# Will this change to a Trainium2 kernel pass its check?

The kernel runs 3 model parts in a row (gptneo, yuan, nllbd) on the 8 cores of one Trainium2 chip. It is written with Tile and Bass and kept as a source tree under src/, which a build step joins into one file. The check builds it, runs it in the instruction-level simulator with the race detector on, and compares the outputs with a reference. The source before the change passes.

## The change

~~~diff
--- a/src/gptneo/norm.py
+++ b/src/gptneo/norm.py
@@ -1,4 +1,4 @@
-from src.common import flip
+from src.common import flip, vectors
 from src.common.norm import row_stats
 from src.common.types import ALU
 from src.common.vectors import ROWS, first
@@ -10,8 +10,9 @@
     row_stats(core, mem["g_x"], 2048, 1e-5, small[:, 0:24], small[:, 24:26], small[:, 26:28], "g_norm", 0)
     dve.wait_ge(sem["g_norm"], 4)
     dve.tensor_scalar(xn, mem["g_x"], small[:, 24:25], small[:, 27:28], ALU.subtract, ALU.mult).then_inc(sem["g_xn"], 1)
+    vectors.turn(core)
     pe.wait_ge(sem["g_xn"], 1)
-    for eng in (pe, act, dve):
+    for eng in (act, dve):
         eng.wait_ge(sem["vec"], 3)
     gain, bias = (mem["vec"][:, first(ROWS, n) :][:, 0:16] for n in ("gptneo_g_m", "gptneo_b_m"))
     flip.blocks(core, xn, mem["g_hT"], gain, bias, "g_tp", "g_hTa", "g_hTv")
--- a/src/main.py
+++ b/src/main.py
@@ -15,12 +15,10 @@
     nc = tc.nc
     core = Core(tc, ins, schedule.SEMS)
     mem = core.mem
-    with tc.tile_critical(name="front"):
-        schedule.front(core)
     with exchange.opened(core, schedule.SLOTS) as cc:
         core.open(cc, schedule.SLOTS)
-        with tc.tile_critical(name="rest"):
-            schedule.rest(core)
+        with tc.tile_critical(name="stack"):
+            schedule.run(core)
     nc.sync.dma_start(outs[0][:, :], mem["y0"].rearrange("p r f -> p (r f)"))
     for c in range(2):
         half = outs[1][:, 1024 * c : 1024 * c + 1024].rearrange("p (r f) -> p r f", r=8)
--- a/src/nllbd/plan.py
+++ b/src/nllbd/plan.py
@@ -1,19 +1,21 @@
+from src.common.exchange import ARRIVED
 SEMS = ["n_rows", "n_rowe", "n_mem", "n_meme", "n_pay", "n_payt", "n_paye", "n_payc", "n_stat", "n_u", "n_post"]
 SEMS += ["n_flip", "n_flipe", "n_sc", "n_max", "n_exp", "n_prob", "n_pt", "n_pte", "n_mix", "n_mixe", "n_x", "n_xc", "n_xs"]
 SEMS += ["n_ht", "n_hid", "n_dn", "n_dna", "n_dnv", "n_y2", "n_y2e"]
 SITES = ("a", "c", "m")
 SLOTS = [f"n_pay_{s}" for s in SITES] + ["n_mix_a", "n_mix_c", "n_parts", "n_y2_all"]
-W_QKV, W_O, W_CK, W_CV, MEM, W_CQ, W_CO, W_UP, W_DOWN = 29, 32, 33, 34, 35, 36, 37, 38, 39
+W_QKV, W_O, W_CQ, MEM, W_CK, W_CV, W_CO, W_UP, W_DOWN = 29, 32, 33, 34, 35, 36, 37, 38, 39
 WIDTH = {"a": 384, "c": 128, "m": 512}
 COL = {"a": 0, "c": 384, "m": 512}
 BIAS = {"a": "nllbd_b_q", "c": "nllbd_b_cq", "m": "nllbd_b_up"}
 def stream(core):
     mem, ins = core.mem, core.ins
     by_row = lambda n: ins["nllbd_" + n][:, :].rearrange("(r p) n -> p r n", p=128)
-    done = [("y_proj", 2)]
-    loads = [(mem["n_w_qkv"][:, :, 128 * i : 128 * i + 128], by_row("w_" + n), done) for i, n in enumerate("qkv")]
-    loads += [(mem["n_w_" + n], by_row("w_" + n), done) for n in ("o", "ck", "cv")]
-    loads += [(mem["n_mem"], ins["nllbd_mem"][:, :].rearrange("(c p) d -> p c d", p=128), [("y_sc", 32)])]
-    loads += [(mem["n_w_" + n], by_row("w_" + n), done) for n in ("cq", "co")]
-    return loads + [(mem["n_w_" + n], by_row("w_" + n), [("y_sc", 32)]) for n in ("up", "down")]
+    after = lambda slot: [(slot, ARRIVED)]
+    loads = [(mem["n_w_qkv"][:, :, 128 * i : 128 * i + 128], by_row("w_" + n), after("y_mix1")) for i, n in enumerate("qkv")]
+    loads += [(mem["n_w_" + n], by_row("w_" + n), after("n_pay_a")) for n in ("o", "cq")]
+    loads += [(mem["n_mem"], ins["nllbd_mem"][:, :].rearrange("(c p) d -> p c d", p=128), after("n_pay_a"))]
+    loads += [(mem["n_w_" + n], by_row("w_" + n), after("n_pay_a")) for n in ("ck", "cv")]
+    loads += [(mem["n_w_" + n], by_row("w_" + n), after("n_pay_c")) for n in ("co", "up")]
+    return loads + [(mem["n_w_down"], by_row("w_down"), after("n_pay_m"))]
 
--- a/src/schedule.py
+++ b/src/schedule.py
@@ -8,17 +8,15 @@
 from src.yuan import plan as yuan
 SEMS = consts.NAMES + stream.RING_NAMES + vectors.NAMES + gptneo.SEMS + yuan.SEMS + nllbd.SEMS
 SLOTS = exchange.SLOTS + gptneo.SLOTS + yuan.SLOTS + nllbd.SLOTS
-def front(core):
+def run(core):
     gptneo.load_input(core)
     vectors.load(core)
-    stream.issue(core, gptneo.stream(core)[: gptneo.DOWN], 0)
+    loads = gptneo.stream(core)
+    stream.issue(core, loads, 0)
+    stream.issue(core, loads + yuan.stream(core, core.nc.sync.partition_id()) + nllbd.stream(core), len(loads))
     consts.build(core)
-    vectors.turn(core)
+    pid = core.nc.gpsimd.partition_id()
     norm.run(core)
-def rest(core):
-    pid = core.nc.gpsimd.partition_id()
-    loads = gptneo.stream(core) + yuan.stream(core, core.nc.sync.partition_id()) + nllbd.stream(core)
-    stream.issue(core, loads, gptneo.DOWN)
     gptneo.own_input(core, pid)
     vectors.own_gains(core, pid)
     consts.build_late(core)
--- a/src/yuan/plan.py
+++ b/src/yuan/plan.py
@@ -1,4 +1,5 @@
 import concourse.bass as bass
+from src.common.exchange import ARRIVED
 SEMS = ["y_kt", "y_kta", "y_ktv", "y_norm", "y_tp", "y_hTa", "y_hTv", "y_proj", "y_rot", "y_qkv", "y_q", "y_qe", "y_sn", "y_sc"]
 SEMS += ["y_qx", "y_soft", "y_exp", "y_pn", "y_mx", "y_mix", "y_out", "y_y1", "y_res"]
 SLOTS = ["y_mix0", "y_mix1", "y_y1_all"]
@@ -19,5 +20,6 @@
     for c in range(2):
         cols = ins["yuan_w_o"][:, bass.ds(pid * 128 + 1024 * c, 128)].rearrange("(k p) n -> p k n", p=128)
         w_o.append((mem["y_w_o"][:, :, c, :], cols, [("y_proj", 2)]))
+    w[0][2].append(("g_y0_all", ARRIVED))
     return k[:2] + w + k[2:] + v[:4] + w_o + v[4:]
 
~~~

## Review

The diff moves vectors.turn(core) into src/gptneo/norm.py, placed before pe.wait_ge of g_xn, and removes pe from the engines that wait for vec at 3. Which engine does vectors.turn use, what does it wait for, and which counts of vec does it make?

~~~text
$ cat -n src/common/vectors.py | sed -n '1,70p'
1	import concourse.bass as bass
2	NAMES = ["vrow", "brow", "vec", "gown"]
3	ROWS = {"gptneo_g_m": 16, "gptneo_b_m": 16, "yuan_g_a": 16}
4	ROWS |= {f"nllbd_{v}_{s}": 8 for s in "acm" for v in "gb"}
5	WIDTHS = {"gptneo_b_up": 1024, "gptneo_b_down": 256, "yuan_cos": 64, "yuan_sin": 64}
6	WIDTHS |= {f"nllbd_b_{n}": 512 if n == "up" else 128 for n in ("q", "k", "v", "cq", "up", "o", "co", "down", "ck", "cv")}
7	def first(table, name):
8	    names = list(table)
9	    return sum(table[n] for n in names[: names.index(name)])
10	def load(core):
11	    act, mem, ins, sem = core.nc.scalar, core.mem, core.ins, core.sem
12	    for n, rows in ROWS.items():
13	        at = first(ROWS, n)
14	        act.dma_start(mem["vrow"][at : at + rows, :], ins[n][:].rearrange("(r p) -> r p", p=128)).then_inc(sem["vrow"], 16)
15	    for n, width in WIDTHS.items():
16	        at = first(WIDTHS, n)
17	        src = ins[n][:, :] if n.startswith("yuan") else ins[n][:].unsqueeze(0)
18	        act.dma_start(mem["brow"][0:1, at : at + width], src).then_inc(sem["brow"], 16)
19	def turn(core):
20	    pe, dve, mem, sem = core.nc.tensor, core.nc.vector, core.mem, core.sem
21	    pe.wait_ge(sem["const"], 3)
22	    pe.wait_ge(sem["vrow"], 16 * len(ROWS))
23	    pe.transpose(mem["vec_p"], mem["vrow"][0:96, :], mem["ident"][0:96, 0:96]).then_inc(sem["vec"], 1)
24	    dve.wait_ge(sem["vec"], 1)
25	    dve.tensor_copy(mem["vec"], mem["vec_p"]).then_inc(sem["vec"], 1)
26	    dve.tensor_copy(mem["vec_bf"], mem["vec_p"]).then_inc(sem["vec"], 1)
27	def spread_turns(core):
28	    pe, dve, mem, sem = core.nc.tensor, core.nc.vector, core.mem, core.sem
29	    at = first(WIDTHS, "yuan_cos")
30	    pe.wait_ge(sem["brow"], 16 * len(WIDTHS))
31	    pe.matmul(mem["cs_p"], mem["ones"][0:1, :], mem["brow"][0:1, at : at + 128], start=True, stop=True).then_inc(sem["vec"], 1)
32	    dve.wait_ge(sem["vec"], 4)
33	    dve.tensor_copy(mem["cs"].rearrange("p a b -> p (a b)"), mem["cs_p"]).then_inc(sem["vec"], 1)
34	def own_gains(core, pid):
35	    pool, mem, sem = core.nc.gpsimd, core.mem, core.sem
36	    pool.wait_ge(sem["vec"], 3)
37	    for i, s in enumerate("acm"):
38	        x = pool.tensor_copy(mem["gown"][:, i : i + 1], mem["vec"][:, bass.ds(pid + first(ROWS, f"nllbd_g_{s}"), 1)])
39	    x.then_inc(sem["gown"], 1)
~~~

vectors.turn transposes on pe into vec_p and copies on dve after vec 1, giving vec 2 and 3; with the pe wait gone, a later pe write over vec_p loses its order. Where is vec_p placed, beside xn, vrow, g_hT and the n_ and y_ weight tiles of the diff?

~~~text
$ grep -rnE 'vec_p|"vrow"|"xn"|"g_hT"|"small"|n_w_|n_mem|y_w_|"g_tp|"flip' src
src/main.py:8:    spec |= {f"yuan_w_{n}": cols for n in "qkv"}
src/gptneo/norm.py:8:    small, xn = mem["small"], mem["g_xn"]
src/gptneo/norm.py:17:    flip.blocks(core, xn, mem["g_hT"], gain, bias, "g_tp", "g_hTa", "g_hTv")
src/gptneo/plan.py:2:SEMS = ["g_in", "g_own", "g_norm", "g_xn", "g_tp", "g_hTa", "g_hTv", "g_up", "g_hid", "g_dn", "g_pa", "g_pv", "g_y0p", "g_y0"]
src/gptneo/up.py:8:    w, hT, hidT = mem["g_w_up"], mem["g_hT"], mem["g_hidT"]
src/nllbd/norm.py:25:    got, small, u, z = mem["n_got"], mem["small"], mem["n_u"][:, : WIDTH[site]], mem["n_z"][:, : WIDTH[site]]
src/nllbd/norm.py:26:    w = mem[("n_w_qkv", "n_w_cq", "n_w_up")[i]]
src/nllbd/sources.py:9:    pe.wait_ge(sem["n_meme"], c)
src/nllbd/sources.py:11:        x = pe.transpose(mem["n_memp"][:, r, :], mem["n_mem"][:, c, 128 * r : 128 * r + 128], mem["ident"])
src/nllbd/sources.py:12:    x.then_inc(sem["n_mem"], 1)
src/nllbd/sources.py:13:    dve.wait_ge(sem["n_mem"], c + 1)
src/nllbd/sources.py:14:    dve.tensor_copy(mem["n_memT"][:, :, c, :], mem["n_memp"]).then_inc(sem["n_meme"], 1)
src/nllbd/sources.py:18:    pe.wait_ge(sem["n_meme"], 3)
src/nllbd/sources.py:21:        pe.matmul(mem["n_memk"], mem["n_w_ck"][:, r, :], mem["n_memT"][:, r].rearrange("p c t -> p (c t)"), start=r == 0, stop=False)
src/nllbd/sources.py:23:    pe.matmul(mem["n_memk"], mem["brow"][0:1, at : at + 128], mem["ones"][0:1, 0:1].to_broadcast([1, 384]), start=False, stop=True).then_inc(sem["n_mem"], 1)
src/nllbd/sources.py:24:    dve.wait_ge(sem["n_mem"], 4)
src/nllbd/sources.py:25:    dve.tensor_copy(mem["n_ckT"], mem["n_memk"]).then_inc(sem["n_meme"], 1)
src/nllbd/sources.py:29:    pe.wait_ge(sem["n_meme"], 4)
src/nllbd/sources.py:33:            pe.matmul(mem["n_memv"][:, c, :], mem["n_memT"][:, r, c, :], mem["n_w_cv"][:, r, :], start=c == 0 and r == 0, stop=False, skip_group_check=True)
src/nllbd/sources.py:34:        x = pe.matmul(mem["n_memv"][:, c, :], mem["ones"][0:1, :], mem["brow"][0:1, at : at + 128], start=False, stop=True, skip_group_check=True)
src/nllbd/sources.py:35:    x.then_inc(sem["n_mem"], 1)
src/nllbd/sources.py:36:    dve.wait_ge(sem["n_mem"], 5)
src/nllbd/sources.py:37:    dve.tensor_copy(mem["n_cv"], mem["n_memv"]).then_inc(sem["n_meme"], 1)
src/nllbd/plan.py:1:SEMS = ["n_rows", "n_rowe", "n_mem", "n_meme", "n_pay", "n_payt", "n_paye", "n_payc", "n_stat", "n_u", "n_post"]
src/nllbd/plan.py:14:    loads = [(mem["n_w_qkv"][:, :, 128 * i : 128 * i + 128], by_row("w_" + n), done) for i, n in enumerate("qkv")]
src/nllbd/plan.py:15:    loads += [(mem["n_w_" + n], by_row("w_" + n), done) for n in ("o", "ck", "cv")]
src/nllbd/plan.py:16:    loads += [(mem["n_mem"], ins["nllbd_mem"][:, :].rearrange("(c p) d -> p c d", p=128), [("y_sc", 32)])]
src/nllbd/plan.py:17:    loads += [(mem["n_w_" + n], by_row("w_" + n), done) for n in ("cq", "co")]
src/nllbd/plan.py:18:    return loads + [(mem["n_w_" + n], by_row("w_" + n), [("y_sc", 32)]) for n in ("up", "down")]
src/nllbd/ffn.py:19:            x = pe.matmul(mem[f"n_dn{n}"], mem["n_hidT"][:, m, :], mem["n_w_down"][:, m, 512 * n : 512 * n + 512], start=m == 0, stop=m == 3)
src/nllbd/prepare.py:9:    w, ps, cols = mem[("n_w_qkv", "n_w_cq", "n_w_up")[i]], mem["n_rowp"][:, : WIDTH[site]], slice(COL[site], COL[site] + WIDTH[site])
src/nllbd/prepare.py:15:    pe.wait_ge(sem["n_meme"], (0, 3, 5)[i])
src/nllbd/attend.py:20:    n, kT, small = 128 * BLOCKS[i], mem[("n_kT", "n_ckT")[i]], mem["small"]
src/nllbd/attend.py:24:        pe.wait_ge(sem["n_meme"], 5)
src/nllbd/residual.py:21:        x = pe.matmul(acc, mem["n_mixes"][:, r, :], mem[("n_w_o", "n_w_co")[i]][:, r, :], start=False, stop=r == 7)
src/common/arena.py:9:    "y_w_qkv": (R3, (16, 3, 256), BF),
src/common/arena.py:13:    "y_w_o": (R3, (16, 2, 128), BF),
src/common/arena.py:14:    "n_w_qkv": (R3 + 8 * KB, (8, 384), BF),
src/common/arena.py:15:    **{f"n_w_{n}": (R3 + k * KB, (8, 128), BF) for n, k in (("o", 14), ("ck", 16), ("cv", 18), ("cq", 20), ("co", 22))},
src/common/arena.py:16:    "n_w_up": (R4, (8, 512), BF),
(63 lines in all)
~~~

The capped list of 40 lines did not show vec_p but showed src/common/arena.py giving y_w_o at R3 and n_w_qkv, n_w_o, n_w_ck at R3 plus fixed offsets. Which SBUF bytes do the tiles take in lines 1 to 80, and which of the weight tiles overlap?

~~~text
$ cat -n src/common/arena.py | sed -n '1,80p'
1	from src.common.types import BF, F32
2	KB = 1024
3	R1, R2, R3, R4, R5, R6, R7, R8 = (k * KB for k in (0, 32, 64, 88, 120, 152, 160, 162))
4	TOP = 204 * KB
5	REGIONS = {
6	    "g_w_up": (R1, (16, 1024), BF),
7	    "g_w_down": (R2, (8, 2048), BF),
8	    "y_k0": (R4, (32, 512), BF),
9	    "y_w_qkv": (R3, (16, 3, 256), BF),
10	    "y_k1": (R1, (32, 512), BF),
11	    "y_v0": (R2, (32, 512), BF),
12	    "y_v1": (R5, (32, 512), BF),
13	    "y_w_o": (R3, (16, 2, 128), BF),
14	    "n_w_qkv": (R3 + 8 * KB, (8, 384), BF),
15	    **{f"n_w_{n}": (R3 + k * KB, (8, 128), BF) for n, k in (("o", 14), ("ck", 16), ("cv", 18), ("cq", 20), ("co", 22))},
16	    "n_w_up": (R4, (8, 512), BF),
17	    "n_w_down": (R4 + 8 * KB, (4, 1024), BF),
18	    "n_mem": (R4 + 16 * KB, (3, 1024), BF),
19	    "n_memT": (R4 + 22 * KB, (8, 3, 128), BF),
20	    "y_qx": (R6, (32, 128), BF),
21	    "y_px": (R7, (32, 4, 4), BF),
22	}
23	GPTNEO = {
24	    "g_x": (R8, (2048,), BF),
25	    "g_xn": (R8 + 4 * KB, (2048,), BF),
26	    "g_hT": (R8 + 8 * KB, (16, 128), BF),
27	    "g_hidT": (R8 + 12 * KB, (8, 128), BF),
28	    "g_part": (R8 + 14 * KB, (8, 256), BF),
29	    "g_got": (R8 + 18 * KB, (8, 256), BF),
30	}
31	YUAN = {
32	    "y_y0T": (R8, (16, 128), BF),
33	    "y_t1": (R8 + 4 * KB, (4, 2, 64), F32),
34	    "y_t2": (R8 + 6 * KB, (4, 2, 64), F32),
35	    "y_qkv": (R8 + 8 * KB, (6, 128), BF),
36	    "y_qm": (R8 + 9 * KB + 512, (2, 128), BF),
37	    "y_km": (R8 + 10 * KB, (2, 128), BF),
38	    "y_vT": (R8 + 10 * KB + 512, (2, 128), BF),
39	    "y_diag": (R8 + 11 * KB, (128,), BF),
40	    "y_pv": (R8 + 11 * KB + 512, (128,), F32),
41	    "y_s": (R8 + 12 * KB, (132,), F32),
42	    "y_p": (R8 + 12 * KB + 544, (132,), F32),
43	    "y_pb": (R8 + 13 * KB + 128, (128,), BF),
44	    "y_pt": (R8 + 13 * KB + 384, (4, 32), BF),
45	    "y_sq": (R8 + 14 * KB, (2048,), BF),
46	    "y_mix": (R8 + 18 * KB, (2, 8, 2, 64), BF),
47	}
48	NLLBD = {
49	    "n_rows": (R1, (2, 1024), F32),
50	    "n_z": (R1 + 8 * KB, (512,), F32),
51	    "n_out": (R1 + 10 * KB, (512,), BF),
52	    "n_got": (R1 + 11 * KB, (8, 140), BF),
53	    "n_mixes": (R1 + 14 * KB, (8, 128), BF),
54	    "n_p": (R1 + 16 * KB, (2, 384), F32),
55	    "n_pb": (R1 + 19 * KB, (2, 384), BF),
56	    "n_pT": (R1 + 21 * KB, (2, 3, 128), BF),
57	    "n_part": (R1 + 23 * KB, (8, 128), BF),
58	    "n_parts": (R1 + 25 * KB, (8, 128), BF),
59	    "y2": (R1 + 27 * KB, (8, 128), BF),
60	    "n_hidT": (R1 + 29 * KB, (4, 128), BF),
61	    "n_x": (R1 + 30 * KB, (128,), F32),
62	    "n_x_bf": (R1 + 30 * KB + 512, (128,), BF),
63	    "n_x_lo": (R1 + 30 * KB + 768, (128,), BF),
64	    "n_y2_own": (R1 + 31 * KB, (128,), BF),
65	    "n_qT": (R1 + 31 * KB + 256, (128,), BF),
66	    "n_kT": (R1 + 31 * KB + 512, (128,), BF),
67	    "n_mix_own": (R1 + 31 * KB + 768, (128,), BF),
68	    "n_pay": (R4 + 28 * KB, (140,), BF),
69	    "n_ckT": (R4 + 29 * KB, (384,), BF),
70	    "n_cv": (R4 + 30 * KB, (3, 128), BF),
71	}
72	KEPT = {
73	    "y0": (R8 + 22 * KB, (8, 256), BF),
74	    "y1": (R8 + 26 * KB, (8, 256), BF),
75	    "brow": (R8 + 30 * KB, (3072,), BF),
76	    "y0_own": (R8 + 36 * KB, (256,), BF),
77	    "y_mix_own": (R8 + 36 * KB + 512, (2, 2, 64), BF),
78	    "y1_own": (R8 + 37 * KB, (256,), BF),
79	    "y0_res": (R8 + 37 * KB + 512, (2, 128), BF),
80	    "x_own": (R8 + 38 * KB, (256,), BF),
~~~

The listing of src/common/arena.py stopped at line 80, before any PSUM tile. Where do lines 81 to 140 place vec_p in PSUM?

~~~text
$ cat -n src/common/arena.py | sed -n '81,140p'
81	    "vrow": (R8 + 38 * KB + 512, (128,), BF),
82	    "mask": (R8 + 38 * KB + 768, (128,), BF),
83	    "ident": (R8 + 39 * KB, (128,), BF),
84	    "ones": (R8 + 39 * KB + 256, (128,), BF),
85	    "cs": (R8 + 39 * KB + 512, (2, 64), BF),
86	    "vec": (R8 + 40 * KB, (96,), F32),
87	    "vec_bf": (R8 + 40 * KB + 384, (96,), BF),
88	    "small": (R8 + 40 * KB + 576, (40,), F32),
89	    "half": (R8 + 40 * KB + 736, (1,), F32),
90	    "gown": (R8 + 40 * KB + 768, (3,), F32),
91	}
92	SBUF = REGIONS | GPTNEO | YUAN | NLLBD | KEPT
93	PSUM = {
94	    "vec_p": (0, (96,), BF),
95	    "cs_p": (7, (128,), F32),
96	    **{f"t{i}": (i, (4, 128), BF) for i in range(4)},
97	    **{f"g_dn{i}": (i, (2, 256), F32) for i in range(4)},
98	    **{f"g_up{i}": (4 + i, (4, 128), F32) for i in range(2)},
99	    "g_y0": (6, (256,), F32),
100	    **{f"y_kt{i}": ((4, 5, 7)[i], (2, 512), BF) for i in range(3)},
101	    "y_qk": (6, (4, 2, 64), F32),
102	    "y_v": (0, (256,), F32),
103	    "y_tp": (1, (6, 128), BF),
104	    "y_sn": (1, (2, 128), F32),
105	    "y_pn": (1, (128,), F32),
106	    **{f"y_sc{i}": (2 + i, (4, 4, 32), F32) for i in range(2)},
107	    **{f"y_mx{i}": ((0, 6)[i], (128,), F32) for i in range(2)},
108	    "y_y1": (2, (256,), F32),
109	    "n_u": (0, (512,), F32),
110	    "n_mx": (0, (128,), F32),
111	    "n_payp": (1, (128,), BF),
112	    "n_tp": (1, (2, 128), BF),
113	    "n_htp": (1, (4, 128), BF),
114	    **{f"n_sc{h}": (2 + h, (384,), F32) for h in range(2)},
115	    **{f"n_dn{h}": (2 + h, (512,), F32) for h in range(2)},
116	    **{f"n_pt{h}": (4 + h, (3, 128), BF) for h in range(2)},
117	    "n_rowp": (6, (512,), F32),
118	    "n_memp": (6, (8, 128), BF),
119	    "n_memk": (6, (384,), F32),
120	    "n_memv": (6, (3, 128), F32),
121	    "n_y": (7, (128,), F32),
122	}
~~~

PSUM bank 0 holds both vec_p (line 94) and t0 (line 96); y_w_qkv starts at R3, like y_w_o, and n_w_qkv lies inside it; y_k1 at R1 covers g_w_up. Does flip.blocks, called in src/gptneo/norm.py, write t0 on pe with a wait of its own on the dve copies of vec_p?

~~~text
$ cat -n src/common/flip.py | sed -n '1,40p'
1	from src.common.types import ACT, ALU
2	def blocks(core, x, out, gain, bias, tp, by_act, by_dve):
3	    pe, act, dve, mem, sem = core.nc.tensor, core.nc.scalar, core.nc.vector, core.mem, core.sem
4	    for q in range(4):
5	        bank = mem[f"t{q}"]
6	        for j in range(4):
7	            k = 4 * q + j
8	            i = pe.transpose(bank[:, j, :], x[:, 128 * k : 128 * k + 128], mem["ident"])
9	        i.then_inc(sem[tp], 1)
10	        if q % 2 == 0:
11	            act.wait_ge(sem[tp], q + 1)
12	        else:
13	            dve.wait_ge(sem[tp], q + 1)
14	        for j in range(4):
15	            k = 4 * q + j
16	            scale = gain[:, k : k + 1]
17	            if q % 2 == 0 and bias is not None:
18	                i = act.activation(out[:, k, :], bank[:, j, :], ACT.Identity, bias=bias[:, k : k + 1], scale=scale)
19	            elif q % 2 == 0:
20	                i = act.activation(out[:, k, :], bank[:, j, :], ACT.Copy, scale=scale)
21	            elif bias is not None:
22	                i = dve.tensor_scalar(out[:, k, :], bank[:, j, :], scale, bias[:, k : k + 1], ALU.mult, ALU.add)
23	            else:
24	                i = dve.tensor_scalar(out[:, k, :], bank[:, j, :], scale, None, ALU.mult)
25	        i.then_inc(sem[by_act if q % 2 == 0 else by_dve], 1)
~~~

flip.blocks gives pe no wait of its own: its line 8 writes t0 after just the caller's g_xn wait, when dve can still have the vec_p copies to do. The diff also adds ARRIVED waits to loads: where do stream.issue, ARRIVED and core.open lie?

~~~text
$ grep -rnE 'ARRIVED|def issue|def opened|def open|stream\.issue|RING|"g_y0_all"|tile_critical|def take|def arrived' src
src/main.py:18:    with tc.tile_critical(name="front"):
src/main.py:22:        with tc.tile_critical(name="rest"):
src/gptneo/down.py:1:from src.common.stream import RING, RING_NAMES
src/gptneo/down.py:11:        pe.wait_ge(sem[RING_NAMES[(DOWN + c) % RING]], 16 * ((DOWN + c) // RING + 1))
src/gptneo/reduce.py:2:from src.common.exchange import ARRIVED, gather, scatter
src/gptneo/reduce.py:16:    pe.wait_ge(sem["g_parts"], ARRIVED)
src/gptneo/reduce.py:23:    gather(core, y0, y0_own, "g_y0_all", "sent", "R p f -> S p R f")
src/gptneo/plan.py:3:SLOTS = ["g_parts", "g_y0_all"]
src/gptneo/up.py:1:from src.common.stream import RING, RING_NAMES
src/gptneo/up.py:15:        pe.wait_ge(sem[RING_NAMES[(UP + c) % RING]], 16 * ((UP + c) // RING + 1))
src/nllbd/norm.py:1:from src.common.exchange import ARRIVED, gather
src/nllbd/norm.py:28:    dve.wait_ge(sem[f"n_pay_{site}"], ARRIVED)
src/nllbd/norm.py:34:    pe.wait_ge(sem[f"n_pay_{site}"], ARRIVED)
src/nllbd/sources.py:1:from src.common.stream import RING, RING_NAMES
src/nllbd/sources.py:7:        pe.wait_ge(sem[RING_NAMES[MEM % RING]], 16 * (MEM // RING + 1))
src/nllbd/sources.py:17:    pe.wait_ge(sem[RING_NAMES[W_CK % RING]], 16 * (W_CK // RING + 1))
src/nllbd/sources.py:28:    pe.wait_ge(sem[RING_NAMES[W_CV % RING]], 16 * (W_CV // RING + 1))
src/nllbd/ffn.py:1:from src.common.exchange import ARRIVED, gather, scatter
src/nllbd/ffn.py:2:from src.common.stream import RING, RING_NAMES
src/nllbd/ffn.py:15:    pe.wait_ge(sem[RING_NAMES[W_DOWN % RING]], 16 * (W_DOWN // RING + 1))
src/nllbd/ffn.py:38:    pe.wait_ge(sem["n_parts"], ARRIVED)
src/nllbd/ffn.py:46:    dve.wait_ge(sem["n_y2_all"], ARRIVED)
src/nllbd/ffn.py:47:    dve.wait_ge(sem["y_y1_all"], ARRIVED)
src/nllbd/prepare.py:1:from src.common.stream import RING, RING_NAMES
src/nllbd/prepare.py:12:            pe.wait_ge(sem[RING_NAMES[load % RING]], 16 * (load // RING + 1))
src/nllbd/residual.py:1:from src.common.exchange import ARRIVED
src/nllbd/residual.py:2:from src.common.stream import RING, RING_NAMES
src/nllbd/residual.py:18:    pe.wait_ge(sem[RING_NAMES[load % RING]], 16 * (load // RING + 1))
src/nllbd/residual.py:19:    pe.wait_ge(sem[("n_mix_a", "n_mix_c")[i]], ARRIVED)
src/schedule.py:9:SEMS = consts.NAMES + stream.RING_NAMES + vectors.NAMES + gptneo.SEMS + yuan.SEMS + nllbd.SEMS
src/schedule.py:14:    stream.issue(core, gptneo.stream(core)[: gptneo.DOWN], 0)
src/schedule.py:21:    stream.issue(core, loads, gptneo.DOWN)
src/common/core.py:7:    def open(self, cc, slots):
src/common/stream.py:1:RING = 8
src/common/stream.py:2:RING_NAMES = [f"ring{i}" for i in range(RING)]
src/common/stream.py:3:def issue(core, loads, start):
src/common/stream.py:6:        if i >= RING:
src/common/stream.py:7:            sync.wait_ge(core.sem[RING_NAMES[i % RING]], 16 * (i // RING))
src/common/stream.py:10:        sync.dma_start(dst, src).then_inc(core.sem[RING_NAMES[i % RING]], 16)
src/common/exchange.py:2:ARRIVED = 16
(55 lines in all)
~~~

The grep put ARRIVED at 16 in src/common/exchange.py and showed pe waiting on ring counts in src/nllbd; the diff delays n_ loads to slot arrivals and reorders the W_ indices. In which order does src/schedule.py run the consumers, and can pe wait for a load that itself waits for a later slot?

~~~text
$ cat -n src/schedule.py | sed -n '1,70p'
1	from src.common import consts, exchange, stream, vectors
2	from src.gptneo import down, norm, reduce, up
3	from src.gptneo import plan as gptneo
4	from src.nllbd import attend, ffn, prepare, residual, sources
5	from src.nllbd import norm as norms
6	from src.nllbd import plan as nllbd
7	from src.yuan import keys, output, project, rotary, scores, softmax, values
8	from src.yuan import plan as yuan
9	SEMS = consts.NAMES + stream.RING_NAMES + vectors.NAMES + gptneo.SEMS + yuan.SEMS + nllbd.SEMS
10	SLOTS = exchange.SLOTS + gptneo.SLOTS + yuan.SLOTS + nllbd.SLOTS
11	def front(core):
12	    gptneo.load_input(core)
13	    vectors.load(core)
14	    stream.issue(core, gptneo.stream(core)[: gptneo.DOWN], 0)
15	    consts.build(core)
16	    vectors.turn(core)
17	    norm.run(core)
18	def rest(core):
19	    pid = core.nc.gpsimd.partition_id()
20	    loads = gptneo.stream(core) + yuan.stream(core, core.nc.sync.partition_id()) + nllbd.stream(core)
21	    stream.issue(core, loads, gptneo.DOWN)
22	    gptneo.own_input(core, pid)
23	    vectors.own_gains(core, pid)
24	    consts.build_late(core)
25	    up.run(core)
26	    vectors.spread_turns(core)
27	    down.run(core)
28	    reduce.send_parts(core)
29	    keys.transpose(core, range(0, 8))
30	    reduce.run(core)
31	    output.residual(core, pid)
32	    keys.transpose(core, range(8, 12))
33	    project.run(core)
34	    rotary.turn(core)
35	    keys.transpose(core, range(12, 16))
36	    rotary.flip(core)
37	    rotary.expand(core, 0)
38	    scores.new(core)
39	    for n in range(16, 32):
40	        scores.cached(core, 0, [2 * n - 32, 2 * n - 31])
41	        keys.transpose(core, [n])
42	    rotary.expand(core, 1)
43	    softmax.run(core, 0)
44	    scores.cached(core, 1, range(32))
45	    values.run(core, 0, range(4))
46	    values.send(core, 0)
47	    softmax.run(core, 1)
48	    values.run(core, 1, range(3))
49	    output.part(core, 0)
50	    values.run(core, 1, [3])
51	    values.send(core, 1)
52	    prepare.row(core, 0, 0)
53	    output.part(core, 1)
54	    output.finish(core)
55	    decode(core)
56	def decode(core):
57	    mem = core.mem
58	    norms.send(core, 0, mem["y1_own"][:, 0:128], mem["y1_own"][:, 0:128])
59	    prepare.row(core, 0, 1)
60	    norms.project(core, 0)
61	    output.spread(core)
62	    attend.queries(core, 0)
63	    attend.run(core, 0)
64	    for c in range(3):
65	        sources.flip(core, c)
66	    residual.add(core, 0)
67	    norms.send(core, 1, mem["n_x"], mem["n_x_bf"])
68	    residual.keep(core, 0)
69	    prepare.row(core, 1, 0)
70	    prepare.row(core, 1, 1)
~~~

The diff appends a g_y0_all wait to w[0][2] in src/yuan/plan.py and keeps w between the y_k loads. Which waits guard y_w_qkv, y_k1, y_v0 and y_w_o there, and could the old lines share one wait list among loads?

~~~text
$ cat -n src/yuan/plan.py | sed -n '1,30p'
1	import concourse.bass as bass
2	SEMS = ["y_kt", "y_kta", "y_ktv", "y_norm", "y_tp", "y_hTa", "y_hTv", "y_proj", "y_rot", "y_qkv", "y_q", "y_qe", "y_sn", "y_sc"]
3	SEMS += ["y_qx", "y_soft", "y_exp", "y_pn", "y_mx", "y_mix", "y_out", "y_y1", "y_res"]
4	SLOTS = ["y_mix0", "y_mix1", "y_y1_all"]
5	K0, W_QKV, K0B, K1, V0, W_O, V1 = 8, 10, 13, 15, 19, 23, 25
6	BANKS = 32
7	def cache(core, which, chunk):
8	    src = core.ins[f"yuan_{which}_past"][:, :, :, :].rearrange("(n l) h (s j) e -> (l h s) n (j e)", l=2, j=4)
9	    dst = core.mem[f"y_{which}{chunk // 4}"]
10	    return dst[:, 8 * (chunk % 4) : 8 * (chunk % 4) + 8, :], src[:, 8 * chunk : 8 * chunk + 8, :]
11	def stream(core, pid):
12	    mem, ins = core.mem, core.ins
13	    w = [(mem["y_w_qkv"][:, :, i, :], ins[f"yuan_w_{n}"][:, :].rearrange("(k p) n -> p k n", p=128), []) for i, n in enumerate("qkv")]
14	    k = [(*cache(core, "k", c), []) for c in range(8)]
15	    k[4][2].append(("g_up", 2))
16	    v = [(*cache(core, "v", c), []) for c in range(8)]
17	    v[0][2].append(("g_dn", 4))
18	    w_o = []
19	    for c in range(2):
20	        cols = ins["yuan_w_o"][:, bass.ds(pid * 128 + 1024 * c, 128)].rearrange("(k p) n -> p k n", p=128)
21	        w_o.append((mem["y_w_o"][:, :, c, :], cols, [("y_proj", 2)]))
22	    return k[:2] + w + k[2:] + v[:4] + w_o + v[4:]
~~~

Which consumer in src/nllbd/prepare.py waits for the n_w_up load, which the diff makes wait for n_pay_c?

~~~text
$ cat -n src/nllbd/prepare.py | sed -n '1,45p'
1	from src.common.stream import RING, RING_NAMES
2	from src.common.vectors import ROWS, WIDTHS, first
3	from src.nllbd.plan import BIAS, COL, SITES, W_CQ, W_QKV, W_UP, WIDTH
4	LOADS = ((W_QKV, W_QKV + 1, W_QKV + 2), (W_CQ,), (W_UP,))
5	VECTORS = [(f"nllbd_g_{s}", f"nllbd_b_{s}") for s in SITES]
6	def row(core, i, j):
7	    pe, act, mem, sem = core.nc.tensor, core.nc.scalar, core.mem, core.sem
8	    site = SITES[i]
9	    w, ps, cols = mem[("n_w_qkv", "n_w_cq", "n_w_up")[i]], mem["n_rowp"][:, : WIDTH[site]], slice(COL[site], COL[site] + WIDTH[site])
10	    if j == 0:
11	        for load in LOADS[i]:
12	            pe.wait_ge(sem[RING_NAMES[load % RING]], 16 * (load // RING + 1))
13	    pe.wait_ge(sem["y_mix"], 2)
14	    pe.wait_ge(sem["n_rowe"], 2 * i + j)
15	    pe.wait_ge(sem["n_meme"], (0, 3, 5)[i])
16	    at = first(ROWS, VECTORS[i][j])
17	    for r in range(8):
18	        vec = mem["vec_bf"][:, at + r : at + r + 1].to_broadcast([128, 128])
19	        x = pe.matmul(ps, vec, w[:, r, :], start=r == 0, stop=r == 7 and j == 0)
20	    if j == 1:
21	        b = first(WIDTHS, BIAS[site])
22	        x = pe.matmul(ps, mem["ones"][0:1, :], mem["brow"][0:1, b : b + WIDTH[site]], start=False, stop=True)
23	    x.then_inc(sem["n_rows"], 1)
24	    act.wait_ge(sem["n_rows"], 2 * i + j + 1)
25	    act.copy(mem["n_rows"][:, j, cols], ps).then_inc(sem["n_rowe"], 1)
~~~

src/schedule.py runs reduce.run before project.run, sends y_mix 0 and 1 before prepare.row 0, and norms.send 0 before sources.flip; each yuan load has a wait list of its own, and row(1, 0) waits for W_CQ. Which calls send the exchanges of the slots?

~~~text
$ cat -n src/common/exchange.py | sed -n '1,60p'
1	SLOTS = ["sent"]
2	ARRIVED = 16
3	LANDING = ["g_got", "y0", "y_mix", "y1", "n_got", "n_mixes", "n_parts", "y2"]
4	def opened(core, slots):
5	    return core.tc.collective(replica_groups=[list(range(8))], sems=len(slots), shared_outs=[core.mem[n] for n in LANDING])
6	def gather(core, out, own, arrived, sent, pattern):
7	    core.cc.remote_dma_broadcast_einops(out, own, remote_sem=core.slot[arrived], local_sem=core.slot[sent], repeat=pattern)
8	def scatter(core, out, parts, arrived, sent, pattern, sizes):
9	    core.cc.remote_dma_broadcast_einops(out, parts, remote_sem=core.slot[arrived], local_sem=core.slot[sent], rearrange=pattern, sizes=sizes)
~~~

With the diff, the g_y0_all wait of the first y_w_qkv load stands ahead of k[2:]; does keys.transpose for range(0, 8), run before reduce.run, need a load after it?

~~~text
$ cat -n src/yuan/keys.py | sed -n '1,40p'
1	from src.common.stream import RING, RING_NAMES
2	from src.yuan.plan import K0, K0B, K1
3	def emptied_by_dve(n):
4	    return 2 * (n // 3) + (1 if n % 3 == 0 else 2)
5	def load_of(chunk):
6	    return K0 + chunk if chunk < 2 else K0B + chunk - 2
7	def transpose(core, banks):
8	    nc, mem, sem = core.nc, core.mem, core.sem
9	    pe, act, dve = nc.tensor, nc.scalar, nc.vector
10	    for n in banks:
11	        if n % 4 == 0:
12	            i = load_of(n // 4)
13	            pe.wait_ge(sem[RING_NAMES[i % RING]], 16 * (i // RING + 1))
14	        if n >= 3:
15	            if n % 3 == 1:
16	                pe.wait_ge(sem["y_kta"], n // 3)
17	            else:
18	                pe.wait_ge(sem["y_ktv"], emptied_by_dve(n - 3))
19	        elif n == 2:
20	            pe.wait_ge(sem["vec"], 5)
21	        ps = mem[f"y_kt{n % 3}"]
22	        for g in (2 * n, 2 * n + 1):
23	            for j in range(4):
24	                at = slice(128 * j, 128 * j + 128)
25	                i = pe.transpose(ps[:, g % 2, at], mem[f"y_k{g // 32}"][:, g % 32, at], mem["ident"])
26	        i.then_inc(sem["y_kt"], 1)
27	        out = mem[f"y_k{n // 16}"][:, 2 * n % 32 : 2 * n % 32 + 2, :]
28	        eng = act if n % 3 == 1 else dve
29	        eng.wait_ge(sem["y_kt"], n + 1)
30	        if n % 3 == 1:
31	            act.copy(out, ps).then_inc(sem["y_kta"], 1)
32	        else:
33	            dve.tensor_copy(out, ps).then_inc(sem["y_ktv"], 1)
~~~

Lines 52 to 70 of src/schedule.py were printed earlier, where the decode steps past prepare.row(core, 1, 1) were cut off. Do the steps that use n_w_up and n_w_down come before or after the sends for n_pay_c and n_pay_m that the new loads wait for?

~~~text
$ cat -n src/schedule.py | sed -n '56,95p'
56	def decode(core):
57	    mem = core.mem
58	    norms.send(core, 0, mem["y1_own"][:, 0:128], mem["y1_own"][:, 0:128])
59	    prepare.row(core, 0, 1)
60	    norms.project(core, 0)
61	    output.spread(core)
62	    attend.queries(core, 0)
63	    attend.run(core, 0)
64	    for c in range(3):
65	        sources.flip(core, c)
66	    residual.add(core, 0)
67	    norms.send(core, 1, mem["n_x"], mem["n_x_bf"])
68	    residual.keep(core, 0)
69	    prepare.row(core, 1, 0)
70	    prepare.row(core, 1, 1)
71	    sources.keys(core)
72	    norms.project(core, 1)
73	    sources.values(core)
74	    attend.queries(core, 1)
75	    attend.run(core, 1)
76	    prepare.row(core, 2, 0)
77	    residual.add(core, 1)
78	    norms.send(core, 2, mem["n_x"], mem["n_x_bf"])
79	    residual.keep(core, 1)
80	    prepare.row(core, 2, 1)
81	    norms.project(core, 2)
82	    ffn.run(core)
83	    ffn.reduce(core)
~~~

The last lines showed each prepare.row and sources step standing after the send whose slot its load awaits; keys.transpose for banks 0 to 7 needs K0 and K0+1, ahead of the y_w_qkv wait. Which result does the check give for the unguarded overwrite of vec_p by t0 in PSUM bank 0?

## Verdict

1. The change puts vectors.turn after the tensor_scalar that increments g_xn and drops pe's wait for vec 3; it also merges the critical sections and delays loads.
2. vec_p and t0 both start PSUM bank 0 (src/common/arena.py:94, 96). Dve reads vec_p twice (src/common/vectors.py:25-26); flip.blocks has pe write t0 without a wait (src/common/flip.py:8). Before, pe waited for vec 3, after both reads.
3. Now pe waits for g_xn 1 alone, which dve gives before it starts the copies. Pe can write t0 while dve reads vec_p; the vec 3 waits on act and dve do not hold pe. This hazard likely fires.
4. Weights: W_ indices 29 to 39 match the new load order. n_w_qkv at R3+8 KB lies past the 8 KB of y_w_o but inside y_w_qkv; its new y_mix1 wait likely comes after y_proj, whose increment was not read. The n_w_up and n_mem regions over y_k0 likewise likely follow y_sc; open.
5. Queue: keys.transpose of banks 0 to 7 needs k[:2], ahead of the g_y0_all wait; banks 8 on follow reduce.run. W_UP and W_DOWN are used after sends 1 and 2 in src/schedule.py:67, 78. The engine that sends was not read, nor was the whole body of stream.issue, so a deadlock or build refusal stays open but weighs less.
6. The race of step 3 weighs most.

Forecast: data race.

## The check

~~~text
tile_stack_gptneo_yuan_nllbd.py: 32 modules, 1036 lines
E   concourse.bass_interp.WorkerRaceCondition: Worker process crashed during simulation: 1 (exit code 1), 2 (exit code 1), 3 (exit code 1), 4 (exit code 1), 5 (exit code 1), 6 (exit code 1), 7 (exit code 1), 8 (exit code 1)
E   Worker 1 raised bass_rust.PsumBankConflict: PSUM bank conflict (core 0): DVE READ(bank0) and the earlier PE WRITE(bank0) both use PSUM bank 0, partitions 0-31, and nothing orders them: the earlier instruction is PE instruction #2 and engine DVE is only synchronized with PE instructions through #1. Two engines may not access one 2048-byte PSUM bank within the same 32-partition quadrant at the same time, reads included and whether or not their bytes overlap (here partitions 0-127 on PE and 0-127 on DVE): the bank is one single-ported RAM per partition and the hardware does not arbitrate. On trn2 the NEFF runs to completion and NRT reports TRAINIUM_NC_ERROR_TYPE_PSUM_COLLISION (NRT_EXEC_COMPLETED_WITH_ERR, code 1004), a colliding read can return corrupted data and a colliding Activation or DVE write is mostly dropped; measured for every pairing of a PE write, an Activation read or write and a DVE read or write in one block, clean across quadrants and across banks. Order the two with a semaphore wait, or put them on different banks. (neuron-cc's scheduler fences such pairs, in a pass
E   Prior Instruction I-280 :  PE Matmult wait:S[g_xn]>=1 out=[dt.bfloat16@bank0_set:[[1024, 128], [1, 128]]] in=[dt.bfloat16@timed_kernel/ident_241_set:[[128, 128], [1, 128]], dt.bfloat16@timed_kernel/g_xn_254_set:[[2048, 128], [1, 128]]] start_tensor_calc=True stop_tensor_calc=True is_transpose=True tile_size=(128, 128) tile_position=(0, 0)  layer=timed_kernel
E   Current Instruction I-273 : DVE TensorCopy wait:S[vec]>=1 out=[dt.float32@timed_kernel/vec_272_set:[[96, 128], [1, 96]]] in=[dt.bfloat16@bank0_set:[[1024, 128], [1, 96]]]  update:S[vec]++1 layer=timed_kernel
E   Prior WRITE AP: PhysicalAccessPattern(ap=[[1024, 128], [1, 128]], offset=0, dtype=dt.bfloat16, dynamic_ap_info=None, memref='bank0', memsetref='bank0_set', shape_register=None, bass_ap=None)
E   Current READ AP: PhysicalAccessPattern(ap=[[1024, 128], [1, 96]], offset=0, dtype=dt.bfloat16, dynamic_ap_info=None, memref='bank0', memsetref='bank0_set', shape_register=None, bass_ap=None)
E   Prior Instruction Traceback:
E     File "test_sim_stack_gptneo_yuan_nllbd.py", line 1161, in test_tile_stack_gptneo_yuan_nllbd
E       _rtest()
E     File "test_sim_stack_gptneo_yuan_nllbd.py", line 867, in test_tile_stack_gptneo_yuan_nllbd
E       _ret = tile_stack_gptneo_yuan_nllbd_kernel(tc, ins, outs)
E     File "src/main.py:21, in tile_stack_gptneo_yuan_nllbd_kernel
E       schedule__run(core)
E     File "src/schedule.py:19, in schedule__run
E       gptneo_norm__run(core)
E     File "src/gptneo/norm.py:18, in gptneo_norm__run
E       common_flip__blocks(core, xn, mem["g_hT"], gain, bias, "g_tp", "g_hTa", "g_hTv")
E     File "src/common/flip.py:8, in common_flip__blocks
E       i = pe.transpose(bank[:, j, :], x[:, 128 * k : 128 * k + 128], mem["ident"])
E   Current Instruction Traceback:
E     File "test_sim_stack_gptneo_yuan_nllbd.py", line 1161, in test_tile_stack_gptneo_yuan_nllbd
E       _rtest()
E     File "test_sim_stack_gptneo_yuan_nllbd.py", line 867, in test_tile_stack_gptneo_yuan_nllbd
E       _ret = tile_stack_gptneo_yuan_nllbd_kernel(tc, ins, outs)
E     File "src/main.py:21, in tile_stack_gptneo_yuan_nllbd_kernel
E       schedule__run(core)
E     File "src/schedule.py:19, in schedule__run
E       gptneo_norm__run(core)
E     File "src/gptneo/norm.py:13, in gptneo_norm__run
E       common_vectors__turn(core)
E     File "src/common/vectors.py:25, in common_vectors__turn
E       dve.tensor_copy(mem["vec"], mem["vec_p"]).then_inc(sem["vec"], 1)
E   (The other workers' errors are in this exception's `raised`, and on stderr.)
1 failed
~~~

## Finding the cause

The check answered with a PSUM bank conflict: the DVE read at src/common/vectors.py:25 and the PE write at src/common/flip.py:8, both in bank 0, are not ordered. Does a restored PE wait for vec 3 before flip.blocks remove this conflict and let the run finish?

The message names the DVE read of vec_p in src/common/vectors.py:25 and the earlier PE transpose in src/common/flip.py:8, both in PSUM bank 0 (src/common/arena.py:94 and 96 place vec_p and t0 there). PE makes its vec_p transpose, then waits for g_xn 1. The change calls vectors.turn after the DVE tensor_scalar that gives g_xn, so that count comes before both DVE copies, which bring vec to 2 and 3. Nothing then orders PE's write of t0 after DVE's reads of vec_p. The loop in src/gptneo/norm.py held PE until vec reached 3; the change took pe out of it, and the waits left there hold just act and dve, which do not hold the PE queue. The moved turn alone would be ordered by the old loop.

~~~diff
--- a/src/gptneo/norm.py
+++ b/src/gptneo/norm.py
@@ -12,7 +12,7 @@
     dve.tensor_scalar(xn, mem["g_x"], small[:, 24:25], small[:, 27:28], ALU.subtract, ALU.mult).then_inc(sem["g_xn"], 1)
     vectors.turn(core)
     pe.wait_ge(sem["g_xn"], 1)
-    for eng in (act, dve):
+    for eng in (pe, act, dve):
         eng.wait_ge(sem["vec"], 3)
     gain, bias = (mem["vec"][:, first(ROWS, n) :][:, 0:16] for n in ("gptneo_g_m", "gptneo_b_m"))
     flip.blocks(core, xn, mem["g_hT"], gain, bias, "g_tp", "g_hTa", "g_hTv")
~~~

PE passes vec 3 after both DVE copies of vec_p, so the bank 0 conflict should go. The turn stays behind the normalisation, as the change intends. The check likely passes; the later waits of the load stream, whose issue body was not read, are the remaining risk.

~~~text
tile_stack_gptneo_yuan_nllbd.py: 32 modules, 1036 lines
Relative error of output 0 in the simulator: 2.730e-03
Relative error of output 1 in the simulator: 3.998e-03
Relative error of output 2 in the simulator: 6.298e-03
1 passed
~~~

## Why

src/common/arena.py places vec_p and t0 in PSUM bank 0. The change calls vectors.turn after the DVE tensor_scalar that increments g_xn, and takes PE out of the wait for vec 3 in src/gptneo/norm.py. Nothing then holds PE's write of t0 (src/common/flip.py:8) behind the DVE copies of vec_p (src/common/vectors.py:25-26). The first run stopped with a PsumBankConflict naming that write and the copy at line 25. The second run differed in one line, PE restored to the vec 3 wait, and passed; no run tried the removed wait with the old place of the turn. In the source before the change and in the version that passed, PE waited for vec 3, reached after both copies, before writing t0; with g_xn as its last wait, the check failed.

Read before the verdict: src/common/vectors.py:1-70, src/common/arena.py:1-80, src/common/arena.py:81-140, src/common/flip.py:1-40, src/schedule.py:1-70, src/yuan/plan.py:1-30, src/nllbd/prepare.py:1-45, src/common/exchange.py:1-60, src/yuan/keys.py:1-40, src/schedule.py:56-95.
